# Will this change to a Trainium2 kernel pass its check?

The kernel runs 3 model parts in a row (persimmon, moonl, qwen317) on the 8 cores of one Trainium2 chip. It is written with Tile and Bass and kept as a source tree under src/, which a build step joins into one file. The check builds it, runs it in the instruction-level simulator with the race detector on, and compares the outputs with a reference. The source before the change passes.

## The change

~~~diff
--- a/src/persimmon/norm_in.py
+++ b/src/persimmon/norm_in.py
@@ -8,20 +8,21 @@
     job.touch(m.norm_cols16, m.norm_cols)
     hold(job.dve, *job.norm_cols_marks)
     job.norm_cols_ready = job.V.tick(job.dve.tensor_copy(m.norm_cols[:], m.norm_cols16[:]))
-def norm_tile(job, t, on_act=False):
-    m, dve = job.mem, job.dve
-    x = m.x[:, t, :]
-    if on_act:
-        job.touch(m.room4, m.norm_junk)
-        less, scale, ready = layer_stats_on_act(job, x, WIDTH, EPS, m.room4, m.norm_junk[:], [job.x_marks[t], job.room4_read])
-        hold(dve, ready)
-        job.room4_read = normed = job.V.tick(dve.tensor_scalar(x, x, less, scale, Op.add, Op.mult))
-        return normed
+def norm_tile(job, t):
+    m, dve, x = job.mem, job.dve, job.mem.x[:, t, :]
     job.touch(m.room)
     hold(dve, job.x_marks[t])
     mean, scale, ready = layer_stats(job, [x[:, 512 * i : 512 * i + 512] for i in range(4)], EPS, m.room)
     hold(dve, ready)
     return job.V.tick(dve.tensor_scalar(x, x, mean, scale, Op.subtract, Op.mult))
+def stats_on_act(job, t):
+    m = job.mem
+    job.touch(m.room4, m.norm_junk)
+    return layer_stats_on_act(job, m.x[:, t, :], WIDTH, EPS, m.room4, m.norm_junk[:], [job.x_marks[t]])
+def apply_stats(job, t, less, scale, ready):
+    x = job.mem.x[:, t, :]
+    hold(job.dve, ready)
+    return job.V.tick(job.dve.tensor_scalar(x, x, less, scale, Op.add, Op.mult))
 def flip_tiles(job, tiles, normed, banks, every):
     m, pe, width = job.mem, job.pe, 128 * len(tiles)
     per_bank, marks = 1024 // width, []
--- a/src/persimmon/opening.py
+++ b/src/persimmon/opening.py
@@ -4,8 +4,6 @@
 from src.persimmon.qkv import project, project_one
 from src.persimmon.rotate import Rotation, spread_rows
 from src.persimmon.rotate import tables as turn_tables
-SOON = (0, 1, 2)
-LATE = (3, 4, 5)
 class Opening:
     def __init__(self, job, vectors):
         m = self.mem = job.mem
@@ -21,11 +19,10 @@
         self.own = [plan.load_own_rows(job, half, ()) for half in range(2)]
         self.flip_banks, job.v_marks, job.qkT_marks = m.ring(6, 7), [None] * 6, [None] * 6
         self.rotation, self.sets, self.full, self.normed, self.flipped = Rotation(job), {}, {}, {}, {}
-        job.room4_read = None
     def banks(self, t):
         return self.mem.banks[t % 3], self.mem.banks[3 + t % 3]
-    def norm(self, t, on_act=False):
-        self.normed[t] = norm_in.norm_tile(self.job, t, on_act)
+    def norm(self, t):
+        self.normed[t] = norm_in.norm_tile(self.job, t)
     def turn_over(self, tiles, every):
         marks = norm_in.flip_tiles(self.job, tiles, [self.normed[t] for t in tiles], self.flip_banks, every)
         self.flipped.update(dict.fromkeys(tiles, marks))
@@ -43,33 +40,42 @@
         job, m = self.job, self.mem
         self.norm(0)
         norm_in.columns(job)
-        for t in (0, 1):
-            self.turn_over((t,), 2)
-            self.one(t, 0)
-            self.one(t, 1)
-            self.norm(t + 1)
+        self.turn_over((0,), 2)
+        self.one(0, 0)
+        spread_rows(job, self.rows.landed(), (m.banks[2], m.banks[5]))
+        turn_tables(job)
+        self.one(0, 1)
+        self.norm(1)
+        self.turn_over((1,), 2)
+        self.one(1, 0)
+        self.one(1, 1)
+        self.norm(2)
         self.one(0, 2)
         self.one(1, 2)
-        spread_rows(job, self.rows.landed(), (m.banks[2], m.banks[5]))
-        turn_tables(job)
         self.begin(0)
         self.turn_over((2,), 2)
         for which in range(3):
             self.one(2, which)
         self.norm(3)
         self.begin(1)
+        stats = norm_in.stats_on_act(job, 4)
+        self.norm(5)
         self.finish(0)
-        self.norm(5)
-        self.norm(4, on_act=True)
+        self.turn_over((3,), 2)
+        self.all(3)
         self.begin(2)
         self.finish(1)
-        self.turn_over(LATE, 4)
-        for t in LATE:
-            self.all(t)
-            self.flip(t - 3)
-            self.finish(t - 1)
-            if t < 5:
-                self.begin(t)
+        self.normed[4] = norm_in.apply_stats(job, 4, *stats)
+        self.turn_over((4, 5), 4)
+        self.flip(0)
+        self.all(4)
+        self.begin(3)
+        self.finish(2)
+        self.flip(1)
+        self.all(5)
+        self.begin(4)
+        self.finish(3)
+        self.flip(2)
         tables.vectors(job, self.vectors)
         self.flip(3)
         self.begin(5)
--- a/src/schedule.py
+++ b/src/schedule.py
@@ -32,7 +32,7 @@
     m_plan.load_projections(job, [projected])
     steps = p_attention.begin(job).tiles(range(6), sender(job))
     advance(steps, 3)
-    keep(job, m.banks[7], 14)
+    keep(job, m.banks[7], 4)
     opening.close(m.banks[7])
     return opening.own, steps
 def persimmon_attention_up(job):
@@ -101,8 +101,6 @@
         projection = m_project.Projection(job)
         with job.section():
             ready = m_enter.latent(job, 0, own, flipped, m.banks[6])
-            m_plan.load_down(job, [lowered])
-            q_plan.load_keys(job, [lowered])
             m_project.turn_tables(job, m.banks[4], [lowered])
             lat = m_enter.flip_latent(job, 0, ready, m.banks[7])
         x.gather(m.latent0[:], lat[:])
@@ -124,17 +122,18 @@
         with job.section():
             advance(steps, 2)
             projection.banks, projection.swap_banks = m.ring(0, 1, 7), m.ring(4)
-            job.result([m.tokens1], [projection.queries(1)])
+            asked = projection.queries(1)
+            job.result([m.tokens1], [asked])
             projection.arrange(1)
             full = projection.keys_values(1)
-            q_plan.load_weights(job, [full])
-            q_plan.load_small(job, [full])
-    return attention, steps
+            m_plan.load_down(job, [lowered, asked])
+            q_plan.load_keys(job, [lowered, asked])
+    return attention, steps, full
 def send_y0(job, buffer, half):
     rows = getattr(job.mem, f"rows{half}")
     job.exchange.to_first(lambda r: buffer[r], rows[:])
     job.sp.dma_start(buffer[0], rows[:])
-def moonl_attention(job, attention, steps):
+def moonl_attention(job, attention, steps, projected):
     m, x = job.mem, job.exchange
     received = numbered(m, "recv", range(5))
     narrow = lambda t: t[:, : m_config.WIDTH]
@@ -168,12 +167,14 @@
         job.act.preload_act_table_set("silu_and_others")
         for half in range(2):
             with job.section():
-                if half == 0:
-                    q_prepare.tables(job)
                 full = gate_up.blocks(half, range(m_config.HIDDEN_BLOCKS))
                 job.result([getattr(m, f"tokens{half}")], [full])
                 if half:
                     q_plan.load_values(job, [full])
+                    q_prepare.tables(job)
+                else:
+                    q_plan.load_weights(job, [projected])
+                    q_plan.load_small(job, [projected])
     return gate_up, y0
 def moonl_down(job, gate_up):
     m, x = job.mem, job.exchange
@@ -222,8 +223,7 @@
     q_plan.place(job.mem)
     with job.tc.manual_schedule():
         persimmon_attention_up(job)
-        attention, steps = persimmon_down_moonl_entry(job)
-        gate_up, y0 = moonl_attention(job, attention, steps)
+        gate_up, y0 = moonl_attention(job, *persimmon_down_moonl_entry(job))
         y1 = moonl_down(job, gate_up)
         with job.tc.If(job.rank < 1):
             for half in range(2):
~~~

## Review

The diff moves spread_rows and turn_tables between one(0, 0) and one(0, 1) in src/persimmon/opening.py and drops job.room4_read. What is the full order of calls in that file, and which banks, marks and tiles do its methods pass on?

~~~text
$ cat -n src/persimmon/opening.py | sed -n '1,80p'
1	from src.common import norms, tables
2	from src.common.stream import Batch
3	from src.persimmon import norm_in, plan
4	from src.persimmon.qkv import project, project_one
5	from src.persimmon.rotate import Rotation, spread_rows
6	from src.persimmon.rotate import tables as turn_tables
7	SOON = (0, 1, 2)
8	LATE = (3, 4, 5)
9	class Opening:
10	    def __init__(self, job, vectors):
11	        m = self.mem = job.mem
12	        self.job, self.vectors = job, vectors
13	        plan.load_inputs(job)
14	        tables.build(job)
15	        self.rows = Batch(job, job.act, "rows_landed")
16	        plan.load_rows(job, self.rows)
17	        job.act.preload_act_table_set("natural_log_exp_and_others")
18	        norms.constants(job)
19	        plan.load_weights(job)
20	        plan.load_bias_rows(job)
21	        self.own = [plan.load_own_rows(job, half, ()) for half in range(2)]
22	        self.flip_banks, job.v_marks, job.qkT_marks = m.ring(6, 7), [None] * 6, [None] * 6
23	        self.rotation, self.sets, self.full, self.normed, self.flipped = Rotation(job), {}, {}, {}, {}
24	        job.room4_read = None
25	    def banks(self, t):
26	        return self.mem.banks[t % 3], self.mem.banks[3 + t % 3]
27	    def norm(self, t, on_act=False):
28	        self.normed[t] = norm_in.norm_tile(self.job, t, on_act)
29	    def turn_over(self, tiles, every):
30	        marks = norm_in.flip_tiles(self.job, tiles, [self.normed[t] for t in tiles], self.flip_banks, every)
31	        self.flipped.update(dict.fromkeys(tiles, marks))
32	    def one(self, t, which):
33	        self.full[t] = project_one(self.job, t, which, self.flipped[t], self.banks(t)[which == 2])
34	    def all(self, t):
35	        self.full[t] = project(self.job, t, self.flipped[t], *self.banks(t))
36	    def begin(self, t):
37	        self.sets[t] = self.rotation.begin(t, self.full[t], *self.banks(t))
38	    def finish(self, t):
39	        self.rotation.finish(self.sets[t])
40	    def flip(self, t, bank=None):
41	        self.rotation.flip(t, self.sets[t], bank or self.flip_banks.next())
42	    def projections(self):
43	        job, m = self.job, self.mem
44	        self.norm(0)
45	        norm_in.columns(job)
46	        for t in (0, 1):
47	            self.turn_over((t,), 2)
48	            self.one(t, 0)
49	            self.one(t, 1)
50	            self.norm(t + 1)
51	        self.one(0, 2)
52	        self.one(1, 2)
53	        spread_rows(job, self.rows.landed(), (m.banks[2], m.banks[5]))
54	        turn_tables(job)
55	        self.begin(0)
56	        self.turn_over((2,), 2)
57	        for which in range(3):
58	            self.one(2, which)
59	        self.norm(3)
60	        self.begin(1)
61	        self.finish(0)
62	        self.norm(5)
63	        self.norm(4, on_act=True)
64	        self.begin(2)
65	        self.finish(1)
66	        self.turn_over(LATE, 4)
67	        for t in LATE:
68	            self.all(t)
69	            self.flip(t - 3)
70	            self.finish(t - 1)
71	            if t < 5:
72	                self.begin(t)
73	        tables.vectors(job, self.vectors)
74	        self.flip(3)
75	        self.begin(5)
76	        self.flip(4)
77	        return self.full[5]
78	    def close(self, bank):
79	        self.finish(5)
80	        self.flip(5, bank)
~~~

Lines 66-77 give the old order: finish(4) runs in the loop for t equal to 5, before flip(4) at line 76. The diff's new list holds finish(0) to finish(3), and no finish(4) before flip(4). In src/persimmon/rotate.py, imported at line 5, what do begin and finish write, wait for and release?

~~~text
$ cat -n src/persimmon/rotate.py | sed -n '1,80p'
1	from concourse import mybir
2	from src.common.norms import inverse_root
3	from src.common.order import Ring, hold
4	from src.persimmon.config import EPS, HEAD, SCALE, TILES, TURN
5	Op, Act = mybir.AluOpType, mybir.ActivationFunctionType
6	AX = mybir.AxisListType
7	PARTS = ((slice(0, TURN), slice(TURN, 2 * TURN), -1.0), (slice(TURN, 2 * TURN), slice(0, TURN), 1.0))
8	def spread_rows(job, landed, banks):
9	    m, pe = job.mem, job.pe
10	    job.touch(m.ones, m.small_rows, m.qkv_bias, m.head_gain, *(b.pair for b in banks))
11	    job.ones_ready = job.V.tick(job.dve.memset(m.ones[:], 1.0))
12	    hold(pe, job.ones_ready, landed)
13	    pe.matmul(banks[0].f32, m.ones[:1, :], m.small_rows[:, :512], start=True, stop=True)
14	    full = job.P.tick(pe.matmul(banks[1].f32[:, :384], m.ones[:1, :], m.small_rows[:, 512:], start=True, stop=True))
15	    hold(job.dve, full)
16	    banks[0].free = job.V.tick(job.dve.tensor_copy(m.qkv_bias[:, :512], banks[0].f32))
17	    hold(job.act, full)
18	    job.act.activation(m.qkv_bias[:, 512:], banks[1].f32[:, :256], Act.Copy)
19	    gains = m.head_gain[:].rearrange("p j e -> p (j e)")
20	    banks[1].free = job.A.tick(job.act.activation(gains, banks[1].f32[:, 256:384], Act.Copy))
21	    job.spread_marks = [banks[0].free, banks[1].free, landed]
22	def tables(job):
23	    m, pool, G = job.mem, job.pool, job.G
24	    job.touch(m.turn_a, m.turn_b, m.angles, m.head_gain)
25	    hold(pool, *job.spread_marks)
26	    cos, sin = m.angles[:, 0], m.angles[:, 1]
27	    for j, scale in ((0, SCALE), (1, 1.0)):
28	        every = lambda cut: m.head_gain[:, j, cut].unsqueeze(1).broadcast_to([128, TILES, cut.stop - cut.start])
29	        rest = slice(2 * TURN, HEAD)
30	        for to, other, sign in PARTS:
31	            pool.tensor_tensor(m.turn_a[:, :, j, to], cos, every(to), Op.mult)
32	            last = G.tick(pool.tensor_tensor(m.turn_b[:, :, j, to], sin, every(other), Op.mult))
33	            hold(pool, last)
34	            last = G.tick(pool.tensor_scalar(m.turn_b[:, :, j, to], m.turn_b[:, :, j, to], sign * scale, None, Op.mult))
35	        last = G.tick(pool.tensor_copy(m.turn_a[:, :, j, rest], every(rest)))
36	        if scale != 1.0:
37	            hold(pool, last)
38	            last = G.tick(pool.tensor_scalar(m.turn_a[:, :, j, :], m.turn_a[:, :, j, :], scale, None, Op.mult))
39	    job.turn_ready = last
40	class Scratch:
41	    def __init__(self, m, i):
42	        self.qk, self.turned, self.squares = (getattr(m, f"{n}{i}") for n in ("qk", "turned", "squares"))
43	        self.crossed, self.qkr, self.sums = (getattr(m, f"{n}{i}") for n in ("crossed", "qkr", "qk_sums"))
44	        self.tensors = (self.qk, self.turned, self.squares, self.crossed, self.qkr, self.sums)
45	        self.squared = self.reduced = self.summed = self.flipped = self.ready = None
46	class Rotation:
47	    def __init__(self, job):
48	        self.job, self.sets = job, Ring([Scratch(job.mem, i) for i in range(2)])
49	    def begin(self, t, full, qk_bank, v_bank):
50	        job, m, s = self.job, self.job.mem, self.sets.next()
51	        dve, act, pool = job.dve, job.act, job.pool
52	        job.touch(m.qkv_bias, m.v, m.turn_a, m.turn_b, qk_bank.pair, v_bank.pair, *s.tensors)
53	        hold(dve, full, s.squared, s.summed, *job.spread_marks)
54	        flat = s.qk[:].rearrange("p h e -> p (h e)")
55	        qk = qk_bank.free = job.V.tick(dve.tensor_tensor(flat, qk_bank.f32, m.qkv_bias[:, :512], Op.add))
56	        hold(act, qk, s.reduced)
57	        s.squared = job.A.tick(act.activation(s.squares[:], s.qk[:], Act.Square))
58	        v_bank.free = job.V.tick(dve.tensor_tensor(m.v[:, t, :], v_bank.f32[:, :256], m.qkv_bias[:, 512:], Op.add))
59	        job.v_marks[t] = v_bank.free
60	        four = lambda ap: ap.rearrange("p (j h) e -> p j h e", j=2)
61	        spread = lambda ap: ap.unsqueeze(2).broadcast_to([128, 2, 4, ap.shape[-1]])
62	        hold(pool, qk, job.turn_ready, s.ready)
63	        turned = job.G.tick(pool.tensor_tensor(four(s.turned[:]), four(s.qk[:]), spread(m.turn_a[:, t]), Op.mult))
64	        for to, other, _ in PARTS:
65	            crossed = four(s.crossed[:, :, to])
66	            last = job.G.tick(pool.tensor_tensor(crossed, four(s.qk[:, :, other]), spread(m.turn_b[:, t, :, to]), Op.mult))
67	        hold(pool, turned, last)
68	        both = s.turned[:, :, : 2 * TURN]
69	        s.summed = job.G.tick(pool.tensor_tensor(both, both, s.crossed[:], Op.add))
70	        return s
71	    def finish(self, s):
72	        job, dve = self.job, self.job.dve
73	        sums, scale = s.sums[:, :8], s.sums[:, 8:]
74	        hold(dve, s.squared)
75	        s.reduced = job.V.tick(dve.tensor_reduce(sums, s.squares[:], AX.X, Op.add))
76	        ready = inverse_root(job, scale, sums, 1.0 / HEAD, EPS, s.reduced)
77	        hold(dve, ready, s.summed, s.flipped)
78	        out = s.qkr[:].rearrange("p (h e) -> p h e", h=8)
79	        spread = scale.unsqueeze(2).broadcast_to([128, 8, HEAD])
80	        s.ready = job.V.tick(dve.tensor_tensor(out, s.turned[:], spread, Op.mult))
~~~

Ring at rotate.py line 48 has two Scratch sets, so tiles 2 and 4 share one; finish alone among the printed methods writes s.qkr and s.ready (line 80). The printed lines end at line 80, before flip. What does flip read and wait for after line 80, and does it run without a finish for the same tile?

~~~text
$ cat -n src/persimmon/rotate.py | sed -n '80,110p'
80	        s.ready = job.V.tick(dve.tensor_tensor(out, s.turned[:], spread, Op.mult))
81	    def flip(self, t, s, bank):
82	        job, m, pe = self.job, self.job.mem, self.job.pe
83	        job.touch(m.qkT, m.table16, bank.pair, s.qkr)
84	        hold(pe, s.ready, bank.free)
85	        for j in range(4):
86	            last = pe.transpose(bank.b16[:, 128 * j : 128 * j + 128], s.qkr[:, 128 * j : 128 * j + 128], job.ident)
87	        s.flipped = job.P.tick(last)
88	        hold(job.act, s.flipped)
89	        src = bank.b16[:, :512].rearrange("p (j i) -> p j i", j=4)
90	        bank.free = job.A.tick(job.act.activation(m.qkT[:, :, 128 * t : 128 * t + 128], src, Act.Copy))
91	        job.qkT_marks[t] = bank.free
~~~

Lines 81-91 of rotate.py show it: flip transposes s.qkr into qkT for tile t after s.ready and never calls finish, so flip(4) would read what finish(2) left. Also open are an overlap of room4 and norm_junk, the moved weight loads, q_prepare.tables and keep with 4. Where in src is finish called, and where are room4, room, norm_junk and these loads placed or used?

~~~text
$ grep -rnE '\.finish\(|room4|norm_junk|"room"|m\.room\b|q_plan\.load|load_down|q_prepare\.|def keep|spread_marks|opening\.(close|projections)' src
src/moonl/plan.py:92:def load_down(job, after):
src/schedule.py:31:    projected = opening.projections()
src/schedule.py:36:    opening.close(m.banks[7])
src/schedule.py:104:            m_plan.load_down(job, [lowered])
src/schedule.py:105:            q_plan.load_keys(job, [lowered])
src/schedule.py:130:            q_plan.load_weights(job, [full])
src/schedule.py:131:            q_plan.load_small(job, [full])
src/schedule.py:154:            q_prepare.clear(job, [attention.read])
src/schedule.py:156:            q_prepare.flip_keys(job, range(8), m.ring(2, 3))
src/schedule.py:161:            q_prepare.flip_keys(job, range(8, 16), m.ring(2, 3))
src/schedule.py:172:                    q_prepare.tables(job)
src/schedule.py:176:                    q_plan.load_values(job, [full])
src/common/warm.py:2:def keep(job, bank, n):
src/persimmon/norm_in.py:15:        job.touch(m.room4, m.norm_junk)
src/persimmon/norm_in.py:16:        less, scale, ready = layer_stats_on_act(job, x, WIDTH, EPS, m.room4, m.norm_junk[:], [job.x_marks[t], job.room4_read])
src/persimmon/norm_in.py:18:        job.room4_read = normed = job.V.tick(dve.tensor_scalar(x, x, less, scale, Op.add, Op.mult))
src/persimmon/norm_in.py:20:    job.touch(m.room)
src/persimmon/norm_in.py:22:    mean, scale, ready = layer_stats(job, [x[:, 512 * i : 512 * i + 512] for i in range(4)], EPS, m.room)
src/persimmon/opening.py:24:        job.room4_read = None
src/persimmon/opening.py:39:        self.rotation.finish(self.sets[t])
src/persimmon/opening.py:61:        self.finish(0)
src/persimmon/opening.py:65:        self.finish(1)
src/persimmon/opening.py:70:            self.finish(t - 1)
src/persimmon/opening.py:79:        self.finish(5)
src/persimmon/plan.py:41:    put("norm_junk", (128, 2048), BF16, 173056, (0, 0))
src/persimmon/plan.py:42:    put("room4", (128, 4), F32, 177152, (0, 0))
src/persimmon/plan.py:60:    put("room", (128, 32), F32, 210528, (0, 11))
src/persimmon/rotate.py:21:    job.spread_marks = [banks[0].free, banks[1].free, landed]
src/persimmon/rotate.py:25:    hold(pool, *job.spread_marks)
src/persimmon/rotate.py:53:        hold(dve, full, s.squared, s.summed, *job.spread_marks)
~~~

The list answers: finish runs from opening.py lines 61, 65, 70 and 79, so the change leaves finish(4) nowhere; norm_junk, room4 and room are placed in src/persimmon/plan.py lines 41, 42 and 60. Do the bytes of norm_junk and room4 meet other live tiles there, such as small_rows, head_gain or the Scratch tiles?

~~~text
$ cat -n src/persimmon/plan.py | sed -n '14,84p'
14	    put("gathered0", (128, 8, 16, 48), BF16, 0, (1, 4))
15	    put("gathered1", (128, 8, 16, 48), BF16, 12288, (1, 4))
16	    put("hT", (128, 16, 768), BF16, 24576, (0, 0))
17	    for i in range(6):
18	        put(f"recv{i}", (128, 2048), BF16, 24576 + 4096 * i, (1, 11))
19	    put("wqkv", (128, 3, 16, 256), BF16, 49152, (0, 0))
20	    put("wup", (128, 16, 1024), BF16, 73728, (0, 4))
21	    put("wdn", (128, 8, 2048), BF16, 106496, (0, 6))
22	    put("wo", (128, 2, 2048), BF16, 139264, (0, 2))
23	    put("qkT", (128, 4, 768), BF16, 147456, (0, 2))
24	    put("v", (128, 6, 256), BF16, 153600, (0, 2))
25	    put("hidT", (128, 8, 6, 128), BF16, 139264, (3, 6))
26	    for i in range(2):
27	        put(f"qk{i}", (128, 8, 64), F32, 156672 + 2048 * i, (0, 0))
28	        put(f"turned{i}", (128, 8, 64), F32, 160768 + 2048 * i, (0, 0))
29	        put(f"squares{i}", (128, 8, 64), F32, 164864 + 2048 * i, (0, 0))
30	        put(f"crossed{i}", (128, 8, 32), F32, 168960 + 1024 * i, (0, 0))
31	        put(f"qkr{i}", (128, 512), BF16, 171008 + 1024 * i, (0, 0))
32	        put(f"qk_sums{i}", (128, 16), F32, 192256 + 64 * i, (0, 0))
33	    put("turn_a", (128, 6, 2, 64), F32, 186112, (0, 0))
34	    put("turn_b", (128, 6, 2, 32), F32, 189184, (0, 0))
35	    put("angles", (128, 2, 6, 16), BF16, 177792, (0, 0))
36	    put("head_gain", (128, 2, 64), F32, 183744, (0, 0))
37	    put("small_rows", (1, 896), BF16, 184256, (0, 0))
38	    put("norm_cols16", (128, 2, 16), BF16, 179968, (0, 0))
39	    put("norm_cols", (128, 2, 16), F32, 180032, (0, 0))
40	    put("qkv_bias", (128, 768), BF16, 190720, (0, 0))
41	    put("norm_junk", (128, 2048), BF16, 173056, (0, 0))
42	    put("room4", (128, 4), F32, 177152, (0, 0))
43	    put("table32", (128, 560), F32, 181248, (0, 0))
44	    put("vec_rows", (128, 128), BF16, 183488, (0, 0))
45	    put("res0", (48, 2048), F32, 156672, (1, 5))
46	    put("res1", (48, 2048), F32, 164864, (1, 7))
47	    for i in range(2):
48	        put(f"relu{i}", (128, 384), F32, 151552 + 1536 * i, (3, 4))
49	    attend.place(mem, "p_", 173056, (1, 2))
50	    for i in range(3):
51	        put(f"send{i}", (128, 2048), BF16, 181248 + 4096 * i, (1, 11))
52	    put("flipped0", (128, 16, 48), BF16, 193536, (1, 4))
53	    put("flipped1", (128, 16, 48), BF16, 195072, (1, 4))
54	    put("rows0", (48, 2048), BF16, 196608, (1, 11))
55	    put("rows1", (48, 2048), BF16, 200704, (1, 11))
56	    put("table16", (128, 560), BF16, 204800, (0, 11))
57	    put("vec_cols", (128, 128), F32, 205920, (0, 11))
58	    put("bias_rows", (33, 2048), BF16, 206432, (0, 7))
59	    put("ones", (33, 128), BF16, 211776, (0, 7))
60	    put("room", (128, 32), F32, 210528, (0, 11))
61	    put("room2", (128, 32), F32, 210656, (0, 11))
62	    put("eps", (128, 2), F32, 210784, (0, 11))
63	def load_inputs(job):
64	    m, ins, load = job.mem, job.ins, job.stream.load
65	    job.touch(m.wqkv, m.angles, m.norm_cols16)
66	    x = ins["persimmon_x"]
67	    tile = lambda t: load(m.x[:, t, :], x[128 * t : 128 * t + 128, :])
68	    job.x_marks = [tile(0)]
69	    cols = [load(m.norm_cols16[:, j, :], ins[f"persimmon_{n}"].rearrange("(p k) -> p k", k=16)) for j, n in enumerate(("g_a", "b_a"))]
70	    job.norm_cols_marks, job.wqkv_marks = cols, []
71	    for j, n in enumerate("qkv"):
72	        w = ins[f"persimmon_w_{n}"].rearrange("(p k) c -> p k c", k=16)
73	        job.wqkv_marks.append([load(m.wqkv[:, j, ks, :], w[:, ks, :]) for ks in (slice(0, 8), slice(8, 16))])
74	        job.x_marks.append(tile(j + 1))
75	    job.x_marks += [tile(t) for t in range(4, 6)]
76	def load_rows(job, batch):
77	    m, ins, at = job.mem, job.ins, 0
78	    job.touch(m.small_rows, m.angles)
79	    for n in ("b_q", "b_k", "b_v", "g_qn", "g_kn"):
80	        src = ins[f"persimmon_{n}"].rearrange("(o c) -> o c", o=1)
81	        batch.load(m.small_rows[:, at : at + src.shape[1]], src)
82	        at += src.shape[1]
83	    for j, n in enumerate(("cos", "sin")):
84	        batch.load(m.angles[:, j], ins[f"persimmon_{n}"].rearrange("(t p) c -> p t c", p=128))
~~~

The printed grep named src/schedule.py lines 104, 105, 130 and 131 for the loads that the diff moves. In what order do these sections run, and which marks guard load_down, load_keys, load_weights and load_small?

~~~text
$ cat -n src/schedule.py | sed -n '90,169p'
90	                if t == 3:
91	                    m_project.widen_angles(job)
92	                if t == 4:
93	                    normed = enter_moonl(job, 0)
94	                copies, lowered = p_mlp.down(job, t, rows, banks, (job.up_ready, *job.wdn_marks))
95	                job.result([rows], copies)
96	            x.scatter(received[t][:], rows[:])
97	            if t == 4:
98	                with job.section():
99	                    own, flipped = m_enter.flip(job, 0, m.entry_normed, normed, "moonl_g_a", flips)
100	                x.gather(m.tokens0[:], own[:])
101	        projection = m_project.Projection(job)
102	        with job.section():
103	            ready = m_enter.latent(job, 0, own, flipped, m.banks[6])
104	            m_plan.load_down(job, [lowered])
105	            q_plan.load_keys(job, [lowered])
106	            m_project.turn_tables(job, m.banks[4], [lowered])
107	            lat = m_enter.flip_latent(job, 0, ready, m.banks[7])
108	        x.gather(m.latent0[:], lat[:])
109	        with job.section():
110	            job.result([m.tokens0], [projection.queries(0)])
111	            projection.arrange(0)
112	            normed = enter_moonl(job, 1)
113	        with job.section():
114	            projection.keys_values(0)
115	            own, flipped = m_enter.flip(job, 1, m.entry_normed, normed, "moonl_g_a", flips)
116	        x.gather(m.tokens1[:], own[:])
117	        attention = m_attention.begin(job, projection.marks)
118	        steps = attention.tiles(range(5), sender(job))
119	        with job.section():
120	            ready = m_enter.latent(job, 1, own, flipped, m.banks[6])
121	            advance(steps, 4)
122	            lat = m_enter.flip_latent(job, 1, ready, m.banks[7])
123	        x.gather(m.latent1[:], lat[:])
124	        with job.section():
125	            advance(steps, 2)
126	            projection.banks, projection.swap_banks = m.ring(0, 1, 7), m.ring(4)
127	            job.result([m.tokens1], [projection.queries(1)])
128	            projection.arrange(1)
129	            full = projection.keys_values(1)
130	            q_plan.load_weights(job, [full])
131	            q_plan.load_small(job, [full])
132	    return attention, steps
133	def send_y0(job, buffer, half):
134	    rows = getattr(job.mem, f"rows{half}")
135	    job.exchange.to_first(lambda r: buffer[r], rows[:])
136	    job.sp.dma_start(buffer[0], rows[:])
137	def moonl_attention(job, attention, steps):
138	    m, x = job.mem, job.exchange
139	    received = numbered(m, "recv", range(5))
140	    narrow = lambda t: t[:, : m_config.WIDTH]
141	    y0 = [job.nc.dram_tensor(f"y0_rows{half}", [8, 48, 2048], BF16) for half in range(2)]
142	    buffers = [*(r[:] for r in received), m.tokens0[:], m.tokens1[:], *(y[:, :, :] for y in y0)]
143	    with x.block(buffers, sends=9):
144	        for t in range(5):
145	            with job.section():
146	                _, rows, copies = finish(steps)
147	                job.result([rows], copies)
148	            x.scatter(narrow(received[t]), narrow(rows))
149	            if t == 3:
150	                with job.section():
151	                    normed = m_middle.norm_rows(job, 0, m.ring(0, 1))
152	        assert next(steps, None) is None
153	        with job.section():
154	            q_prepare.clear(job, [attention.read])
155	            job.key_marks = [None] * 8
156	            q_prepare.flip_keys(job, range(8), m.ring(2, 3))
157	            own, _ = m_enter.flip(job, 0, m.middle_normed, normed, "moonl_g_m", (m.banks[4], m.banks[5]))
158	        x.gather(m.tokens0[:], own[:])
159	        with job.section():
160	            normed = m_middle.norm_rows(job, 1, m.ring(0, 1))
161	            q_prepare.flip_keys(job, range(8, 16), m.ring(2, 3))
162	        gate_up = m_mlp.GateUp(job)
163	        with job.section():
164	            own, _ = m_enter.flip(job, 1, m.middle_normed, normed, "moonl_g_m", (m.banks[4], m.banks[5]))
165	        x.gather(m.tokens1[:], own[:])
166	        for half in range(2):
167	            send_y0(job, y0[half], half)
168	        job.act.preload_act_table_set("silu_and_others")
169	        for half in range(2):
~~~

The plan lines end norm_junk and room4 at 177168, below angles at 177792, and above qkr1, which ends at 173056, so no opening tile of those lines meets them; in the diff, load_down and load_keys come after asked, and load_weights and load_small wait for projected. Which files hold the moved loads, set their marks and wait for them?

~~~text
$ grep -rnE 'def load_(keys|weights|small|values|down)|def tables|_marks\b.*=|hold\(.*_marks|q_plan|class Stream|def load\(' src
src/qwen317/project.py:9:    hold(pe, job.h3_ready, bank.free, *job.wqkv3_marks)
src/qwen317/project.py:15:    hold(dve, full, *job.small3_marks)
src/qwen317/plan.py:37:def load_keys(job, after):
src/qwen317/plan.py:41:    job.kcache_marks = [job.stream.load(m.kcache[:, 4 * i : 4 * i + 4, :], src[:, 4 * i : 4 * i + 4], after) for i in range(4)]
src/qwen317/plan.py:42:def load_values(job, after):
src/qwen317/plan.py:46:    job.vcache_marks = [job.stream.load(m.vcache[:, 4 * i : 4 * i + 4], src[:, 4 * i : 4 * i + 4], after) for i in range(4)]
src/qwen317/plan.py:47:def load_weights(job, after):
src/qwen317/plan.py:50:    job.wqkv3_marks = []
src/qwen317/plan.py:56:def load_small(job, after):
src/qwen317/plan.py:59:    job.small3_marks = []
src/qwen317/prepare.py:11:        hold(pe, bank.free, job.kcache_marks[pair // 2])
src/qwen317/prepare.py:23:        job.key_marks[pair] = bank.free
src/qwen317/prepare.py:24:def tables(job):
src/qwen317/prepare.py:27:    hold(pool, *job.small3_marks)
src/qwen317/attend.py:21:    hold(pe, flip_bank.free, bank.free, *job.key_marks)
src/qwen317/attend.py:52:    hold(pe, flip_bank.free, bank.free, *job.vcache_marks)
src/moonl/mlp.py:16:        hold(pe, *job.wgu_marks)
src/moonl/project.py:9:    hold(pool, *job.angle2_marks)
src/moonl/project.py:50:        hold(pe, *job.wq2_marks)
src/moonl/plan.py:62:    job.wq2_marks = []
src/moonl/plan.py:68:    job.angle2_marks = []
src/moonl/plan.py:71:        job.angle2_marks.append(load(m.angles2[:, j], src.rearrange("(t p) c -> p t c", p=128)))
src/moonl/plan.py:86:    job.wgu_marks = []
src/moonl/plan.py:92:def load_down(job, after):
src/moonl/plan.py:96:    job.wdn2_marks = [job.stream.load(m.wdn2[:, 2 * i : 2 * i + 2, :], w[:, 2 * i : 2 * i + 2, :], after) for i in range(2)]
src/moonl/enter.py:35:    hold(dve, scaled, *job.angle2_marks)
src/moonl/attention.py:12:        self.out_marks = (job.wo2_ready,)
src/moonl/middle.py:10:    hold(job.dve, *job.tail_marks[half])
src/schedule.py:21:from src.qwen317 import plan as q_plan
src/schedule.py:30:    opening = p_opening.Opening(job, p_plan.VECTORS + m_plan.VECTORS + q_plan.VECTORS)
src/schedule.py:77:    job.tail_marks[half] = p_tail.rows_out(job, half, m.ring(6, 7))[-1:]
src/schedule.py:83:    job.tail_marks, job.normed2_read, job.latn_read = [None, None], None, None
src/schedule.py:105:            q_plan.load_keys(job, [lowered])
src/schedule.py:130:            q_plan.load_weights(job, [full])
src/schedule.py:131:            q_plan.load_small(job, [full])
src/schedule.py:155:            job.key_marks = [None] * 8
src/schedule.py:176:                    q_plan.load_values(job, [full])
src/schedule.py:222:    q_plan.place(job.mem)
src/common/stream.py:2:class Stream:
src/common/stream.py:6:    def load(self, dst, src, after=()):
(67 lines in all)
~~~

The grep put the qwen317 load functions and their marks in src/qwen317/plan.py, from line 37 on, and waits for some of them in qwen317/prepare.py lines 11 and 27 and project.py lines 9 and 15. At which offsets and in which phases do kcache, wqkv3, the small tiles and the tables lie, and what do the loads touch?

~~~text
$ cat -n src/qwen317/plan.py | sed -n '1,70p'
1	import numpy as np
2	from src.common.arena import BF16, F32
3	EIGHT = ("core_a", "core_b", "hbm")
4	SHARDS = {
5	    **{f"qwen317_w_{n}": (None, EIGHT) for n in "qkv"},
6	    **{f"qwen317_{n}_past": (None, EIGHT, None, None) for n in "kv"},
7	    "qwen317_w_o": (EIGHT, None),
8	}
9	VECTORS = ["qwen317_g_a"]
10	def place(mem):
11	    put = mem.place
12	    put("kcache", (128, 16, 512), BF16, 106496, (7, 11))
13	    put("wqkv3", (128, 16, 512), BF16, 57344, (8, 11))
14	    put("wo3", (128, 2, 2048), BF16, 49152, (8, 11))
15	    put("vcache", (128, 16, 4, 128), BF16, 73728, (10, 11))
16	    put("spread_q", (128, 16, 32), BF16, 98304, (9, 11))
17	    put("spread_p", (128, 4, 16, 32), BF16, 99328, (9, 11))
18	    put("gain3", (32, 2, 128), BF16, 206432, (8, 11))
19	    put("angles3", (32, 2, 64), BF16, 206944, (8, 11))
20	    put("turn3", (32, 2, 2, 128), F32, 207200, (8, 11))
21	    put("pick", (32, 2), F32, 209248, (8, 11))
22	    put("x3", (16, 2048), F32, 0, (11, 11))
23	    put("h3", (16, 2048), BF16, 8192, (11, 11))
24	    put("h3T", (128, 16, 32), BF16, 23424, (11, 11))
25	    put("qk3", (32, 2, 128), F32, 12800, (11, 11))
26	    put("v3", (32, 128), F32, 13824, (11, 11))
27	    put("turned3", (32, 2, 128), F32, 14336, (11, 11))
28	    put("crossed3", (32, 2, 128), F32, 15360, (11, 11))
29	    put("junk3", (32, 128), F32, 16384, (11, 11))
30	    put("qkr3", (32, 2, 128), BF16, 16896, (11, 11))
31	    put("stats3", (32, 16), F32, 17408, (11, 11))
32	    put("p3", (32, 512), BF16, 17472, (11, 11))
33	    put("mix3", (32, 128), F32, 18496, (11, 11))
34	    put("mixr3", (32, 128), BF16, 19008, (11, 11))
35	    put("mixT3", (128, 32), BF16, 19264, (11, 11))
36	    put("y3", (16, 2048), BF16, 19328, (11, 11))
37	def load_keys(job, after):
38	    m = job.mem
39	    job.touch(m.kcache)
40	    src = job.ins["qwen317_k_past"].rearrange("b o (p j) e -> p (b o) (j e)", j=4)
41	    job.kcache_marks = [job.stream.load(m.kcache[:, 4 * i : 4 * i + 4, :], src[:, 4 * i : 4 * i + 4], after) for i in range(4)]
42	def load_values(job, after):
43	    m = job.mem
44	    job.touch(m.vcache)
45	    src = job.ins["qwen317_v_past"].rearrange("b o (p j) e -> p (b o) j e", j=4)
46	    job.vcache_marks = [job.stream.load(m.vcache[:, 4 * i : 4 * i + 4], src[:, 4 * i : 4 * i + 4], after) for i in range(4)]
47	def load_weights(job, after):
48	    m, load = job.mem, job.stream.load
49	    job.touch(m.wqkv3, m.wo3)
50	    job.wqkv3_marks = []
51	    for n, at, width in (("q", 0, 256), ("k", 256, 128), ("v", 384, 128)):
52	        w = job.ins[f"qwen317_w_{n}"].rearrange("(k p) c -> p k c", p=128)
53	        job.wqkv3_marks.append(load(m.wqkv3[:, :, at : at + width], w, after))
54	    wo = job.ins["qwen317_w_o"].rearrange("(k p) c -> p k c", p=128)
55	    job.wo3_mark = load(m.wo3[:], wo, after)
56	def load_small(job, after):
57	    m, ins, load = job.mem, job.ins, job.stream.load
58	    job.touch(m.gain3, m.angles3, m.pick)
59	    job.small3_marks = []
60	    for j, n in enumerate(("g_qn", "g_kn")):
61	        g = ins[f"qwen317_{n}"].rearrange("(o c) -> o c", o=1).broadcast_to([32, 128])
62	        job.small3_marks.append(load(m.gain3[:, j, :], g, after))
63	    for j, n in enumerate(("cos", "sin")):
64	        job.small3_marks.append(load(m.angles3[:, j, :], ins[f"qwen317_{n}"].broadcast_to([32, 64]), after))
65	    pick = job.nc.inline_tensor((np.arange(32)[:, None] % 2 == np.arange(2)[None, :]).astype(np.float32), name="pick")
66	    job.small3_marks.append(load(m.pick[:], pick[:, :], after))
~~~

The diff shows load_down moving beside load_keys behind asked; src/moonl/plan.py holds load_down at lines 92 to 96. Which bytes does wdn2 take there, beside those of kcache and wqkv3?

~~~text
$ cat -n src/moonl/plan.py | sed -n '8,87p'
8	    "moonl_w_lift": (None, FOUR),
9	    "moonl_w_o": (FOUR, None),
10	    "moonl_w_gate": (None, EIGHT),
11	    "moonl_w_up": (None, EIGHT),
12	    "moonl_w_down": (EIGHT, None),
13	}
14	VECTORS = [f"moonl_{n}" for n in ("g_a", "g_c", "g_m")]
15	def place(mem):
16	    put = mem.place
17	    put("tokens0", (128, 8, 12, 48), BF16, 0, (5, 9))
18	    put("tokens1", (128, 8, 12, 32), BF16, 9216, (5, 9))
19	    put("latent0", (128, 8, 4, 48), BF16, 15360, (5, 7))
20	    put("latent1", (128, 8, 4, 32), BF16, 18432, (5, 7))
21	    put("v2", (128, 5, 256), BF16, 20480, (7, 8))
22	    put("krT", (128, 5, 128), BF16, 23040, (7, 8))
23	    put("wq2", (128, 12, 384), BF16, 49152, (1, 7))
24	    put("wkv", (128, 12, 448), BF16, 58368, (1, 7))
25	    put("wlift", (128, 3, 512), BF16, 69120, (1, 7))
26	    put("wgu", (128, 12, 1024), BF16, 73728, (5, 9))
27	    put("wo2", (128, 2, 1536), BF16, 98304, (5, 8))
28	    put("wdn2", (128, 4, 1536), BF16, 139264, (7, 10))
29	    put("qnT", (128, 2, 5, 128), BF16, 151552, (7, 8))
30	    put("knT", (128, 2, 5, 128), BF16, 154112, (7, 8))
31	    put("hid2T", (128, 4, 5, 128), BF16, 151552, (9, 10))
32	    put("res20", (48, 1536), F32, 156672, (8, 11))
33	    put("res21", (32, 1536), F32, 164864, (8, 11))
34	    attend.place(mem, "m_", 173056, (8, 8))
35	    put("own0", (128, 12, 48), BF16, 193536, (5, 10))
36	    put("ownlat0", (128, 4, 48), BF16, 194688, (5, 10))
37	    put("own1", (128, 12, 32), BF16, 195072, (5, 10))
38	    put("ownlat1", (128, 4, 32), BF16, 195840, (5, 10))
39	    put("entry_normed", (48, 1536), BF16, 156672, (6, 7))
40	    put("middle_normed", (48, 1536), BF16, 130048, (8, 10))
41	    put("lat32", (48, 128), F32, 104448, (5, 7))
42	    put("latn", (48, 512), BF16, 104960, (5, 7))
43	    put("room3", (128, 8), F32, 210816, (5, 11))
44	    put("own_angles", (48, 2, 2, 32), BF16, 210848, (1, 7))
45	    put("angles2", (128, 2, 5, 32), BF16, 211104, (1, 7))
46	    put("odd_flag", (128, 1), F32, 211744, (0, 8))
47	    put("qrT", (128, 5, 128), BF16, 122880, (7, 8))
48	    put("wide_angles", (128, 2, 5, 128), BF16, 176896, (5, 7))
49	    put("latp", (128, 3, 5, 128), BF16, 173056, (7, 7))
50	    put("qt", (128, 384), F32, 135424, (7, 7))
51	    put("qx", (128, 384), F32, 136960, (7, 7))
52	    put("qraw", (128, 384), BF16, 138496, (7, 7))
53	    for i in range(2):
54	        put(f"turn2_{i}", (128, 5, 128), F32, 124160 + 2560 * i, (7, 7))
55	        put(f"silu{i}", (128, 384), F32, 134144 + 1536 * i, (9, 9))
56	def load_projections(job, after):
57	    m, ins, load = job.mem, job.ins, job.stream.load
58	    job.touch(m.wq2, m.wkv, m.wlift, m.angles2, m.own_angles, m.odd_flag)
59	    odd = job.rank % 2
60	    by_block = lambda name: ins[f"moonl_{name}"].rearrange("(k p) c -> p k c", p=128)
61	    job.wkv_mark = load(m.wkv[:], by_block("w_kv"), after)
62	    job.wq2_marks = []
63	    for h in range(2):
64	        for first, width, at in ((0, 128, 128 * h), (128, 64, 256 + 64 * h)):
65	            src = by_block("w_q")[:, :, bass.ds(odd * 192 + (192 * h + first), width)]
66	            job.wq2_marks.append(load(m.wq2[:, :, at : at + width], src, after))
67	    job.wlift_mark = load(m.wlift[:], by_block("w_lift")[:, :, bass.ds(odd * 256, 512)], after)
68	    job.angle2_marks = []
69	    for j, n in enumerate(("cos", "sin")):
70	        src = ins[f"moonl_{n}"]
71	        job.angle2_marks.append(load(m.angles2[:, j], src.rearrange("(t p) c -> p t c", p=128)))
72	        for t in range(5):
73	            half, at = t // 3, 16 * (t % 3)
74	            own = src[bass.ds(job.rank * 16 + 128 * t, 16), :]
75	            job.angle2_marks.append(load(m.own_angles[at : at + 16, half, j, :], own))
76	    flags = job.nc.inline_tensor(np.repeat(np.array([[1.0], [0.0]], np.float32), 128, axis=1), name="odd_flags")
77	    job.flag_mark = load(m.odd_flag[:], flags[bass.ds(odd, 1), :].rearrange("o p -> p o"))
78	def load_attention(job, after):
79	    m, odd = job.mem, job.rank % 2
80	    job.touch(m.wo2)
81	    wo = job.ins["moonl_w_o"][bass.ds(odd * 128, 256), :].rearrange("(k p) c -> p k c", p=128)
82	    job.wo2_mark = job.stream.load(m.wo2[:], wo, after)
83	def load_gate_up(job, after):
84	    m, load = job.mem, job.stream.load
85	    job.touch(m.wgu)
86	    job.wgu_marks = []
87	    for j, n in enumerate(("gate", "up")):
~~~

Both plans answer: kcache at 106496 to 122880, wqkv3 at 57344 to 73728 and wdn2 at 139264. What does src/common/norms.py define for layer_stats_on_act and inverse_root, and which tile holds less and scale while norm(5), finish(0) and finish(1) run?

~~~text
$ grep -rnE . src/common/norms.py
1:from concourse import mybir
2:from src.common.order import hold
3:Act = mybir.ActivationFunctionType
4:EPS = {1e-5: 0, 1e-6: 1}
5:def constants(job):
6:    job.touch(job.mem.eps)
7:    for eps, at in EPS.items():
8:        job.eps_ready = job.V.tick(job.dve.memset(job.mem.eps[:, at : at + 1], eps))
9:def inverse_root(job, out, src, scale, eps, ready):
10:    act, A = job.act, job.A
11:    job.touch(job.mem.eps)
12:    hold(act, ready, job.eps_ready)
13:    last = A.tick(act.activation(out, src, Act.Ln, bias=job.mem.eps[: out.shape[0], EPS[eps] : EPS[eps] + 1], scale=scale))
14:    hold(act, last)
15:    return A.tick(act.activation(out, out, Act.Exp, scale=-0.5))
16:def layer_stats(job, parts, eps, room):
17:    dve, V = job.dve, job.V
18:    for i, part in enumerate(parts):
19:        last = V.tick(dve.bn_stats(room[:, 6 * i : 6 * i + 6], part))
20:    hold(dve, last)
21:    last = V.tick(dve.bn_aggr(room[:, 24:26], room[:, : 6 * len(parts)]))
22:    return room[:, 24:25], room[:, 26:27], inverse_root(job, room[:, 26:27], room[:, 25:26], 1.0, eps, last)
23:def layer_stats_on_act(job, x, n, eps, room, junk, arrived):
24:    act, A = job.act, job.A
25:    hold(act, *arrived)
26:    last = A.tick(act.activation(junk, x, Act.Identity, accum_out=room[:, 0:1]))
27:    hold(act, last)
28:    last = A.tick(act.mul(room[:, 1:2], room[:, 0:1], -1.0 / n))
29:    hold(act, last)
30:    last = A.tick(act.activation(junk, x, Act.Square, bias=room[:, 1:2], accum_out=room[:, 2:3]))
31:    return room[:, 1:2], room[:, 3:4], inverse_root(job, room[:, 3:4], room[:, 2:3], 1.0 / n, eps, last)
~~~

The earlier grep put tables at src/qwen317/prepare.py line 24, with a hold of small3_marks at line 27. Since tables now follows load_small by one section, which engine builds turn3 there, what does it touch, and which mark does it leave for later readers?

~~~text
$ cat -n src/qwen317/prepare.py | sed -n '1,45p'
1	from concourse import mybir
2	from src.common.order import hold
3	from src.qwen317.config import SCALE
4	Op = mybir.AluOpType
5	def flip_keys(job, sequences, banks):
6	    m, pe = job.mem, job.pe
7	    job.touch(m.kcache, m.table16)
8	    for pair in range(sequences.start // 2, sequences.stop // 2):
9	        bank = banks.next()
10	        job.touch(bank.pair)
11	        hold(pe, bank.free, job.kcache_marks[pair // 2])
12	        for i in range(8):
13	            src = m.kcache[:, 2 * pair + i // 4, 128 * (i % 4) : 128 * (i % 4) + 128]
14	            last = pe.transpose(bank.b16[:, 128 * i : 128 * i + 128], src, job.ident)
15	        full = job.P.tick(last)
16	        dst = m.kcache[:, 2 * pair : 2 * pair + 2, :].rearrange("p b k -> p (b k)")
17	        if pair % 2:
18	            hold(job.act, full)
19	            bank.free = job.A.tick(job.act.activation(dst, bank.b16, mybir.ActivationFunctionType.Copy))
20	        else:
21	            hold(job.dve, full)
22	            bank.free = job.V.tick(job.dve.tensor_copy(dst, bank.b16))
23	        job.key_marks[pair] = bank.free
24	def tables(job):
25	    m, pool, G = job.mem, job.pool, job.G
26	    job.touch(m.gain3, m.angles3, m.turn3)
27	    hold(pool, *job.small3_marks)
28	    for j, scale in ((0, SCALE), (1, 1.0)):
29	        for part, sign in ((0, -scale), (1, scale)):
30	            to, other = slice(64 * part, 64 * part + 64), slice(64 - 64 * part, 128 - 64 * part)
31	            a, b = m.turn3[:, 0, j, to], m.turn3[:, 1, j, to]
32	            pool.tensor_tensor(a, m.gain3[:, j, to], m.angles3[:, 0, :], Op.mult)
33	            last = G.tick(pool.tensor_tensor(b, m.gain3[:, j, other], m.angles3[:, 1, :], Op.mult))
34	            hold(pool, last)
35	            pool.tensor_scalar(a, a, scale, None, Op.mult)
36	            job.turn3_ready = G.tick(pool.tensor_scalar(b, b, sign, None, Op.mult))
37	def clear(job, after):
38	    m, pool = job.mem, job.pool
39	    job.touch(m.spread_q, m.spread_p)
40	    hold(pool, *after)
41	    pool.memset(m.spread_q[:], 0.0)
42	    job.cleared = job.G.tick(pool.memset(m.spread_p[:], 0.0))
~~~

Norms lines 23-31 hold less and scale in room4, which norm(5), using room, and inverse_root, using s.sums, do not write; turn3 is built on pool behind small3_marks and leaves turn3_ready. Still open is turn_over with (3,) and (4, 5). Does flip_tiles in src/persimmon/norm_in.py wait for the bank and mark the columns right for these widths and every?

~~~text
$ cat -n src/persimmon/norm_in.py | sed -n '20,60p'
20	    job.touch(m.room)
21	    hold(dve, job.x_marks[t])
22	    mean, scale, ready = layer_stats(job, [x[:, 512 * i : 512 * i + 512] for i in range(4)], EPS, m.room)
23	    hold(dve, ready)
24	    return job.V.tick(dve.tensor_scalar(x, x, mean, scale, Op.subtract, Op.mult))
25	def flip_tiles(job, tiles, normed, banks, every):
26	    m, pe, width = job.mem, job.pe, 128 * len(tiles)
27	    per_bank, marks = 1024 // width, []
28	    job.touch(m.table16, m.norm_cols)
29	    hold(pe, job.tables_ready, *normed)
30	    for first in range(0, BLOCKS, per_bank):
31	        bank, ks = banks.next(), range(first, min(first + per_bank, BLOCKS))
32	        job.touch(bank.pair)
33	        hold(pe, bank.free)
34	        for k in ks:
35	            for j, t in enumerate(tiles):
36	                at = width * (k - first) + 128 * j
37	                src = m.x[:, t, :].rearrange("p (c k) -> p k c", k=BLOCKS)[:, k, :]
38	                last = pe.transpose(bank.b16[:, at : at + 128], src, job.ident)
39	        full = job.P.tick(last)
40	        on_dve = first // per_bank % every == every - 1
41	        hold(job.dve if on_dve else job.act, full, job.norm_cols_ready)
42	        for k in ks:
43	            out = m.hT[:, k, 128 * tiles[0] : 128 * tiles[0] + width]
44	            src = bank.b16[:, width * (k - first) : width * (k - first) + width]
45	            gain, bias = m.norm_cols[:, 0, k : k + 1], m.norm_cols[:, 1, k : k + 1]
46	            if on_dve:
47	                bank.free = job.V.tick(job.dve.tensor_scalar(out, src, gain, bias, Op.mult, Op.add))
48	            else:
49	                bank.free = job.A.tick(job.act.activation(out, src, Act.Identity, bias=bias, scale=gain))
50	            marks.append(bank.free)
51	    return marks
~~~

Lines 30-50 of norm_in.py give eight blocks to a bank for one tile and four for two, each with hold on bank.free and a mark for each block, so turn_over is closed. The missing finish(4) weighs most: the grep over src lists opening.py lines 61, 65, 70 and 79 as the finish calls. Does the check report a mismatch of the outputs?

## Verdict

1. The change unrolls the opening's loop, splits the statistics of tile 4 from their use, moves spread_rows earlier, and delays later loads and q_prepare.tables.
2. Before, finish(4) ran at opening.py line 70 for t equal to 5, ahead of flip(4) at line 76. The new list has finish(0) to finish(3); close adds finish(5). finish(4) is absent.
3. Ring at rotate.py line 48 alternates two Scratch sets, so tiles 0, 2 and 4 share one. begin(4) writes qk, squares, turned and crossed; only finish writes qkr in the printed methods (line 80). flip(4) holds s.ready from finish(2) and transposes qkr of tile 2 into the qkT columns of tile 4. The data is written and ordered, so this gives no race, no bad read and no endless wait, but wrong queries and keys.
4. begin(4)'s pool writes precede begin(5)'s on pool, which finish(5) awaits through s.summed; its square on act precedes the copy of flip(4). The missing waits likely open no race.
5. room4 keeps less and scale apart from room and s.sums; norm_junk and room4 meet none of the opening tiles printed. flip_tiles holds bank.free for either width.
6. The moved loads wait on marks made earlier, and tables holds small3_marks. The stream's queue code and keep were not read and stay open, with less weight.

Forecast: wrong values.

## The check

~~~text
tile_stack_persimmon_moonl_qwen317.py: 39 modules, 1852 lines
Relative error of output 0 in the simulator: 6.971e-02
Relative error of output 1 in the simulator: 6.820e-02
Relative error of output 2 in the simulator: 1.512e-01
E   AssertionError: relative error 6.971303e-02 > 2e-2 in output 0
E   assert 0.06971303305665406 < 0.02
1 failed
~~~

## Finding the cause

The check answers yes: the outputs mismatch, with errors of 6.971e-02, 6.820e-02 and 1.512e-01 against 2e-2, and no race or deadlock is named. Does the changed src/persimmon/opening.py run finish(4) between begin(4) and flip(4)?

~~~text
$ cat -n src/persimmon/opening.py | sed -n '36,90p'
36	        self.rotation.finish(self.sets[t])
37	    def flip(self, t, bank=None):
38	        self.rotation.flip(t, self.sets[t], bank or self.flip_banks.next())
39	    def projections(self):
40	        job, m = self.job, self.mem
41	        self.norm(0)
42	        norm_in.columns(job)
43	        self.turn_over((0,), 2)
44	        self.one(0, 0)
45	        spread_rows(job, self.rows.landed(), (m.banks[2], m.banks[5]))
46	        turn_tables(job)
47	        self.one(0, 1)
48	        self.norm(1)
49	        self.turn_over((1,), 2)
50	        self.one(1, 0)
51	        self.one(1, 1)
52	        self.norm(2)
53	        self.one(0, 2)
54	        self.one(1, 2)
55	        self.begin(0)
56	        self.turn_over((2,), 2)
57	        for which in range(3):
58	            self.one(2, which)
59	        self.norm(3)
60	        self.begin(1)
61	        stats = norm_in.stats_on_act(job, 4)
62	        self.norm(5)
63	        self.finish(0)
64	        self.turn_over((3,), 2)
65	        self.all(3)
66	        self.begin(2)
67	        self.finish(1)
68	        self.normed[4] = norm_in.apply_stats(job, 4, *stats)
69	        self.turn_over((4, 5), 4)
70	        self.flip(0)
71	        self.all(4)
72	        self.begin(3)
73	        self.finish(2)
74	        self.flip(1)
75	        self.all(5)
76	        self.begin(4)
77	        self.finish(3)
78	        self.flip(2)
79	        tables.vectors(job, self.vectors)
80	        self.flip(3)
81	        self.begin(5)
82	        self.flip(4)
83	        return self.full[5]
84	    def close(self, bank):
85	        self.finish(5)
86	        self.flip(5, bank)
87	        tables.columns(self.job, bank)
88	        self.job.result([self.mem.x, self.mem.hT], [self.sets[5].flipped])
~~~

Lines 63 to 82 answer no: finish(4) stands nowhere between begin(4) at line 76 and flip(4) at line 82, and flip(2) at line 78 is the last reader of the shared qkr before it. Does a finish(4) placed right after flip(2) bring the three outputs back within the limit of 2e-2?

The message names output 0 with relative error 6.971e-02 above 2e-2; outputs 1 and 2 are off as well. In the changed src/persimmon/opening.py, begin(4) at line 76 fills the Scratch set that tiles 0, 2 and 4 share, but no finish(4) follows; the source before the change ran it in the loop. So rotate.py line 80 does not write qkr for tile 4. flip(4) at line 82 holds s.ready, which still carries the mark of finish(2), and transposes tile 2's qkr into the qkT columns of tile 4 (rotate.py lines 84-90). The attention of persimmon then uses wrong queries and keys for that tile, and the stages that follow likely inherit the error. The unrolled loop in the diff, which drops finish(4), set it off.

~~~diff
--- a/src/persimmon/opening.py
+++ b/src/persimmon/opening.py
@@ -76,6 +76,7 @@
         self.begin(4)
         self.finish(3)
         self.flip(2)
+        self.finish(4)
         tables.vectors(job, self.vectors)
         self.flip(3)
         self.begin(5)
~~~

The check likely passes, with all three outputs under 2e-2. finish(4) comes after flip(2) has set s.flipped, so its write of qkr waits for that reader, and flip(4) then waits for the new s.ready. No new deadlock or race is expected.

~~~text
tile_stack_persimmon_moonl_qwen317.py: 39 modules, 1853 lines
Relative error of output 0 in the simulator: 3.855e-03
Relative error of output 1 in the simulator: 5.333e-03
Relative error of output 2 in the simulator: 5.064e-03
1 passed
~~~

## Why

In src/persimmon/opening.py the change unrolled the loop and left out finish(4). Tiles 0, 2 and 4 share one Scratch set, because the Ring in src/persimmon/rotate.py holds two and begin takes them in turn. finish writes qkr and sets s.ready; without finish(4), flip(4) waited on the mark left by finish(2) and transposed tile 2's qkr into tile 4's columns of qkT. The check named no race or deadlock, but output 0 had a relative error of 6.971e-02 against a limit of 2e-2. Adding only self.finish(4) after flip(2) brought the three errors to between 3.855e-03 and 5.333e-03, and the check passed. In the source before the change and in the version that passed, each of the six tiles has its begin, then its finish, then its flip; the failing version lacked the finish of tile 4.

Read before the verdict: src/persimmon/opening.py:1-80, src/persimmon/rotate.py:1-80, src/persimmon/rotate.py:80-110, src/persimmon/plan.py:14-84, src/schedule.py:90-169, src/qwen317/plan.py:1-70, src/moonl/plan.py:8-87, src/qwen317/prepare.py:1-45, src/persimmon/norm_in.py:20-60.
